# Will this change to a Trainium2 kernel pass its check?

The kernel runs 3 model parts in a row (gemma1b, dsv2, olmo1) on the 8 cores of one Trainium2 chip. It is written with Tile and Bass and kept as a source tree under src/, which a build step joins into one file. The check builds it, runs it in the instruction-level simulator with the race detector on, and compares the outputs with a reference. The source before the change passes.

## The change

~~~diff
--- a/src/common/consts.py
+++ b/src/common/consts.py
@@ -18,15 +18,17 @@
     "turn32": (CONST + 1024, [128, 128], BF16),
     "turn64": (CONST + 1280, [128, 128], BF16),
     "gain": (CONST + 1536, [128, ROWS], F32),
-    "mask1": (CONST + 1920, [128, 384], BF16),
-    "mask2": (CONST + 2688, [128, 2, 256], BF16),
-    "cos2": (CONST + 3712, [128, 256], BF16),
-    "sin2": (CONST + 4224, [128, 256], BF16),
-    "pos": (CONST + 4736, [128, 4], F32),
+    "mask1": (CONST + 1920, [128, 2, 384], BF16),
+    "mask2": (CONST + 3456, [128, 2, 256], BF16),
+    "cos2": (CONST + 4480, [128, 256], BF16),
+    "sin2": (CONST + 4992, [128, 256], BF16),
+    "pos": (CONST + 5504, [128, 6], F32),
     "eps": (CONST + 7424, [128, 4], F32),
     "ones32": (CONST + 7456, [128, 1], F32),
-    "cos1": (CONST + 4768, [128, 48], BF16),
-    "sin1": (CONST + 4864, [128, 48], BF16),
+    "cos1": (CONST + 5536, [128, 48], BF16),
+    "sin1": (CONST + 5632, [128, 48], BF16),
+    "cosq": (CONST + 5728, [128, 192], BF16),
+    "sinq": (CONST + 6112, [128, 192], BF16),
     "y0t": (CONST + 6528, [128, 9, 48], BF16),
 }
 EPS = [1152 * 1e-6, 256 * 1e-6, 2048 * 1e-6, 512 * 1e-6]
--- a/src/common/setup.py
+++ b/src/common/setup.py
@@ -8,8 +8,9 @@
 TEMPS = {
     "grow": (AT, [128, 128], BF16),
     "key1": (AT + 256, [128, 8, 48], I32),
-    "late": (AT + 1792, [128, 384], F32),
+    "late": (AT + 8448, [128, 2, 384], F32),
     "own": (AT + 3328, [128, 2, 128], BF16),
+    "query": (AT + 7424, [128, 2, 2, 128], BF16),
     "turns": (AT + 3840, [128, 256], F32),
     "grow2": (AT + 4864, [128, 128], BF16),
     "key2": (AT + 5120, [128, 8, 32], I32),
@@ -30,7 +31,9 @@
     for i, name in enumerate(("cos", "sin")):
         mine = ins["gemma1b_" + name].rearrange("(j c) d -> c j d", c=8)[bass.ds(pid, 1), :, :]
         nc.sync.dma_start(t.own[:48, i, :], mine.rearrange("o j d -> (o j) d"))
-    nc.sync.dma_start(c.pos[:, 2:4], t.where[:, bass.ds(pid * 2 + 2, 2)])
+        tiles = ins["gemma1b_" + name].rearrange("(s k p) d -> s p k d", s=2, p=96)
+        nc.sync.dma_start(t.query[:96, i, :, :], tiles[bass.ds(pid % 2, 1), :, :, :].rearrange("o p k d -> (o p) k d"))
+    nc.sync.dma_start(c.pos[:, 2:6], t.where[:, bass.ds(pid * 4 + 2, 4)])
 def load_rest(nc, ins, c, t):
     nc.gpsimd.iota(t.key1[:], [[1, 8], [8, 48]], base=0, channel_multiplier=0)
     nc.gpsimd.dma_start(t.turns[:], t.tables[:, 128:384])
@@ -52,7 +55,7 @@
             dve.up(nc.vector.tensor_scalar(c.gain[:, at : at + count], got[:, at - first : at - first + count], added, factor, ALU.add, ALU.mult))
 def fill_first(nc, lanes, arena, c, t):
     b = arena.banks
-    uses = [c.eps, c.ident, c.ones, c.ident32, c.gain, c.cos1, c.sin1, t.grow, t.own, b[0], b[2]]
+    uses = [c.eps, c.ident, c.ones, c.ident32, c.gain, c.cos1, c.sin1, c.cosq, c.sinq, t.grow, t.own, t.query, b[0], b[2]]
     with lanes.section("setup", uses) as s:
         pe, act, dve = s.pe, s.act, s.dve
         nc.vector.memset(c.ones[:], 1.0)
@@ -63,21 +66,27 @@
         rows = pe.up(nc.tensor.transpose(half(b[0])[:, 0:LATER], t.grow[:LATER, :], c.ident[:LATER, :LATER]))
         for i in range(2):
             last = nc.tensor.transpose(half(b[2])[:, 64 * i : 64 * i + 48], t.own[:48, i, :], c.ident[:48, :48])
+            for k in range(2):
+                at = 128 + 192 * i + 96 * k
+                last = nc.tensor.transpose(half(b[2])[:, at : at + 96], t.query[:96, i, k, :], c.ident[:96, :96])
         own = pe.up(last)
         nc.scalar.wait_ge(pe.sem, own)
         nc.scalar.copy(c.cos1[:], half(b[2])[:, 0:48])
-        act.up(nc.scalar.copy(c.sin1[:], half(b[2])[:, 64:112]))
+        nc.scalar.copy(c.sin1[:], half(b[2])[:, 64:112])
+        nc.scalar.copy(c.cosq[:], half(b[2])[:, 128:320])
+        act.up(nc.scalar.copy(c.sinq[:], half(b[2])[:, 320:512]))
         nc.vector.wait_ge(pe.sem, rows)
         gains(nc, dve, c, half(b[0]), 0, LATER)
 def mask(nc, lanes, c, t):
     with lanes.section("setup.mask", [c.mask1, c.pos, t.key1, t.late]) as s:
         dve = s.dve
         key = t.key1[:].rearrange("p c j -> p (c j)")
-        late = dve.up(nc.vector.tensor_scalar(t.late[:], key, c.pos[:, 2:3], None, ALU.is_gt))
-        nc.vector.wait_ge(dve.sem, late)
-        out = dve.up(nc.vector.scalar_tensor_tensor(t.late[:], key, c.pos[:, 3:4], t.late[:], ALU.is_le, ALU.add))
-        nc.vector.wait_ge(dve.sem, out)
-        dve.up(nc.vector.tensor_scalar(c.mask1[:], t.late[:], FAR, None, ALU.mult))
+        for g in range(2):
+            late = dve.up(nc.vector.tensor_scalar(t.late[:, g, :], key, c.pos[:, 2 + 2 * g : 3 + 2 * g], None, ALU.is_gt))
+            nc.vector.wait_ge(dve.sem, late)
+            out = dve.up(nc.vector.scalar_tensor_tensor(t.late[:, g, :], key, c.pos[:, 3 + 2 * g : 4 + 2 * g], t.late[:, g, :], ALU.is_le, ALU.add))
+            nc.vector.wait_ge(dve.sem, out)
+            dve.up(nc.vector.tensor_scalar(c.mask1[:, g, :], t.late[:, g, :], FAR, None, ALU.mult))
 def fill_rest(nc, lanes, arena, c, t):
     b = arena.banks
     uses = [c.ident, c.ones32, c.turn32, c.turn64, c.gain, c.mask2, c.cos2, c.sin2, c.pos, t.turns, t.grow2, t.key2, t.cs2, t.cs2r, b[1], b[3]]
--- a/src/common/tables.py
+++ b/src/common/tables.py
@@ -13,6 +13,8 @@
     p = np.arange(128)
     cols = [8 * (p % 32) + p // 32 + 4 * tile for tile in range(2)]
     for c in range(8):
-        cols += [8 * (p % 48) + c, 8 * (p % 48) + c - 256]
+        for g in range(2):
+            at = 192 * (c % 2) + 8 * (p % 24) + 4 * g + p // 24
+            cols += [at, at - 256]
     return np.stack(cols, axis=1).astype(np.float32)
 
--- a/src/gemma1b/attn_out.py
+++ b/src/gemma1b/attn_out.py
@@ -1,17 +1,25 @@
 from src.common.consts import ALU, GELU, gain
 from src.common import norms
-from src.gemma1b.config import OWN, TILES
+from src.gemma1b.config import HEADS, OWN, TILES, TURN
 def run(env, m):
     nc, lanes, c, b = env.nc, env.lanes, env.c, env.banks
-    uses = [m.sq, m.xg, m.rs, m.t, m.xt, m.x1, m.h2, c.ones, c.gain, c.eps, b[6], b[7], b[5]]
+    uses = [m.ysums, c.ident, m.sq, m.xg, m.rs, m.t, m.xt, m.x1, m.h2, c.ones, c.gain, c.eps, b[6], b[7], b[5]]
     with lanes.section("gemma.attn_out", uses) as s:
         pe, act, dve = s.pe, s.act, s.dve
-        y = b[6][:, : OWN * TILES].rearrange("p (n t) -> p n t", n=TILES)
-        sq = act.up(norms.squares(nc, m.sq[:], y))
+        for i in range(2):
+            for h in range(HEADS):
+                at = TURN * TILES * i
+                last = nc.tensor.matmul(b[6][:, at : at + TURN * TILES], c.ident[:, :], m.ysums[:, 2 * h + i, :, :], start=h == 0, stop=h == HEADS - 1)
+        full = pe.up(last)
+        y = b[6][:, : OWN * TILES].rearrange("p (s n t) -> p n s t", s=2, n=TILES)
+        halves = lambda ap: ap.rearrange("p n (s t) -> p n s t", s=2)
+        nc.scalar.wait_ge(pe.sem, full)
+        sq = act.up(norms.squares(nc, halves(m.sq[:]), y))
         nc.tensor.wait_ge(act.sem, sq)
         total = pe.up(norms.total(nc, c.ones, b[7][:, :OWN], lambda k: m.sq[:, k, :], TILES))
         nc.vector.wait_ge(act.sem, sq)
-        yg = dve.up(nc.vector.tensor_tensor(m.xg[:], y, norms.over_tokens(gain(c, "gemma1b_g_a2"), OWN), ALU.mult))
+        gains = gain(c, "gemma1b_g_a2").unsqueeze(2).unsqueeze(3).to_broadcast([128, TILES, 2, TURN])
+        yg = dve.up(nc.vector.tensor_tensor(halves(m.xg[:]), y, gains, ALU.mult))
         root = norms.root(nc, s, m.rs[:], b[7][:, :OWN], c.eps[:, 0:1], (pe, total))
         nc.vector.wait_ge(act.sem, root)
         nc.vector.wait_ge(dve.sem, yg)
--- a/src/gemma1b/config.py
+++ b/src/gemma1b/config.py
@@ -4,5 +4,6 @@
 FIRST = 32
 HIDDEN = 864
 HIDDEN_TILES = [(m * 128, min(128, HIDDEN - m * 128)) for m in range(7)]
-EPS = 1e-6
+TURN = 24
+QUERIES = 8 * TURN
 
--- a/src/gemma1b/entry.py
+++ b/src/gemma1b/entry.py
@@ -2,12 +2,12 @@
 from src.common import norms
 from src.common.arena import half
 from src.common.consts import ALU, gain
-from src.gemma1b.config import OWN, TILES
+from src.gemma1b.config import OWN, TILES, TURN
 def load(nc, ins, m, pid):
     nc.sync.dma_start(m.xo[:OWN, :], ins["gemma1b_x"].rearrange("(j c) d -> c j d", c=8)[bass.ds(pid, 1), :, :].rearrange("o j d -> (o j) d"))
 def run(env, m):
     nc, lanes, c, b = env.nc, env.lanes, env.c, env.banks
-    with lanes.section("gemma.entry", [m.xo, m.xt, m.sq, m.xg, m.rs, m.ho, c.ident, c.ones, c.gain, c.eps, b[6], b[7]]) as s:
+    with lanes.section("gemma.entry", [m.xo, m.xt, m.sq, m.xg, m.rs, m.hmine, c.ident, c.ones, c.gain, c.eps, b[6], b[7]]) as s:
         pe, act, dve = s.pe, s.act, s.dve
         for k in range(TILES):
             last = nc.tensor.transpose(half(b[6])[:, 48 * k : 48 * k + 48], m.xo[:OWN, 128 * k : 128 * k + 128], c.ident[:OWN, :OWN])
@@ -23,5 +23,10 @@
         root = norms.root(nc, s, m.rs[:], b[7][:, :OWN], c.eps[:, 0:1], (pe, total))
         nc.vector.wait_ge(act.sem, root)
         nc.vector.wait_ge(dve.sem, xg)
-        dve.up(nc.vector.tensor_tensor(m.ho[:], m.xg[:], norms.over_tiles(m.rs[:], TILES), ALU.mult))
+        halves = lambda ap: ap.rearrange("p n (s t) -> p s n t", s=2)
+        for i in range(2):
+            got = dve.up(nc.vector.tensor_tensor(m.hmine[:, i, :, :], halves(m.xg[:])[:, i, :, :], norms.over_tiles(m.rs[:, TURN * i : TURN * i + TURN], TILES), ALU.mult))
+        nc.vector.wait_ge(dve.sem, got)
+        copies = m.hmine[:, 0:2, :, :].rearrange("p s n t -> p (s n t)").unsqueeze(1).to_broadcast([128, 3, 432])
+        dve.up(nc.vector.tensor_copy(m.hmine[:, 2:8, :, :].rearrange("p (r s) n t -> p r (s n t)", r=3), copies))
 
--- a/src/gemma1b/keys.py
+++ b/src/gemma1b/keys.py
@@ -3,17 +3,17 @@
 from src.gemma1b.config import OWN, TILES
 def run(env, m):
     nc, lanes, c, b = env.nc, env.lanes, env.c, env.banks
-    uses = [m.ho, m.wk, m.wv, m.kprod, m.ksq, m.krs, m.kvo, c.ones, c.gain, c.eps, c.cos1, c.sin1, *b[:4]]
+    uses = [m.hmine, m.wk, m.wv, m.kprod, m.ksq, m.krs, m.kvo, c.ones, c.gain, c.eps, c.cos1, c.sin1, *b[:4]]
     with lanes.section("gemma.keys", uses) as s:
         pe, act, dve = s.pe, s.act, s.dve
         ready = []
         for part in range(2):
             for k in range(TILES):
-                last = nc.tensor.matmul(b[part][:, :OWN], m.wk[:, k, 128 * part : 128 * part + 128], m.ho[:, k, :], start=k == 0, stop=k == TILES - 1)
+                last = nc.tensor.matmul(b[part][:, :OWN], m.wk[:, k, 128 * part : 128 * part + 128], m.hmine[:, 0:2, k, :], start=k == 0, stop=k == TILES - 1)
             ready.append(pe.up(last))
         for part in range(2):
             for k in range(TILES):
-                last = nc.tensor.matmul(b[2][:, OWN * part : OWN * part + OWN], m.wv[:, k, 128 * part : 128 * part + 128], m.ho[:, k, :], start=k == 0, stop=k == TILES - 1)
+                last = nc.tensor.matmul(b[2][:, OWN * part : OWN * part + OWN], m.wv[:, k, 128 * part : 128 * part + 128], m.hmine[:, 0:2, k, :], start=k == 0, stop=k == TILES - 1)
         values = pe.up(last)
         lo, hi = b[0][:, :OWN], b[1][:, :OWN]
         prod = lambda i: m.kprod[:, i, :]
--- a/src/gemma1b/layer.py
+++ b/src/gemma1b/layer.py
@@ -1,17 +1,14 @@
-from src.common.stream import columns
 from src.gemma1b.config import HIDDEN_TILES
 def rows(env, name):
     return env.ins["gemma1b_" + name].rearrange("(k p) n -> p k n", p=128)
 def attention_loads(env, m):
-    wq = rows(env, "w_q")
-    singles = [(m.wk, rows(env, "w_k")), (m.wv, rows(env, "w_v")), (m.wq0, wq[:, :, 0:512]), (m.wq1, wq[:, :, 512:1024]), (m.wo, rows(env, "w_o"))]
-    return [[load] for load in singles]
+    return [[(w, rows(env, name))] for w, name in ((m.wk, "w_k"), (m.wv, "w_v"), (m.wq, "w_q"), (m.wo, "w_o"))]
 def lift_loads(env, m):
-    return [columns(m.gate, rows(env, "w_gate"), 3), columns(m.up, rows(env, "w_up"), 3)]
+    return [[(m.gate, rows(env, "w_gate"))], [(m.up, rows(env, "w_up"))]]
 def lower_loads(env, m):
     down = env.ins["gemma1b_w_down"]
     full = len(HIDDEN_TILES) - 1
     tail = HIDDEN_TILES[-1][1]
     body = down[: 128 * full, :].rearrange("(k p) n -> p k n", p=128)
-    return [[*columns(m.down, body, 4, m.down[:, :full, :]), (m.down, down[128 * full :, :], m.down[:tail, full, :])]]
+    return [[(m.down, body, m.down[:, :full, :]), (m.down, down[128 * full :, :], m.down[:tail, full, :])]]
 
--- a/src/gemma1b/mix.py
+++ b/src/gemma1b/mix.py
@@ -1,23 +1,19 @@
-from src.gemma1b.config import HEADS, OWN, TILES
+from src.common import ffn
+from src.gemma1b.config import QUERIES as Q, TILES
 def run(env, m):
-    nc, lanes, c, b = env.nc, env.lanes, env.c, env.banks
-    uses = [m.v, m.pt, m.mix, m.wo, b[4], b[5], b[6]]
-    with lanes.section("gemma.mix", uses) as s:
-        pe, act, dve = s.pe, s.act, s.dve
+    nc, b = env.nc, env.banks
+    with env.lanes.section("gemma.mix", [m.v, m.pt, m.mix, m.wo, m.yhead, b[0], b[1], b[3], *b[4:8]]) as s:
+        ready = []
         for part in range(2):
             for i in range(3):
-                last = nc.tensor.matmul(b[4 + part][:, :192], m.v[:, i, 128 * part : 128 * part + 128], m.pt[:, i, :], start=i == 0, stop=i == 2)
-            pe.up(last)
-        mix = m.mix[:].rearrange("p (h part) t -> p part h t", part=2)
-        views = [b[4 + part][:, :192].rearrange("p (h t) -> p h t", h=HEADS) for part in range(2)]
-        nc.scalar.wait_ge(pe.sem, 1)
-        act.up(nc.scalar.copy(mix[:, 0, :, :], views[0]))
-        nc.vector.wait_ge(pe.sem, 2)
-        dve.up(nc.vector.tensor_copy(mix[:, 1, :, :], views[1]))
-        nc.tensor.wait_ge(act.sem, 1)
-        nc.tensor.wait_ge(dve.sem, 1)
-        for n in range(TILES):
-            for k in range(2 * HEADS):
-                last = nc.tensor.matmul(b[6][:, OWN * n : OWN * n + OWN], m.wo[:, k, 128 * n : 128 * n + 128], m.mix[:, k, :], start=k == 0, stop=k == 2 * HEADS - 1)
-        pe.up(last)
+                last = nc.tensor.matmul(b[part][:, :Q], m.v[:, i, 128 * part : 128 * part + 128], m.pt[:, i, :], start=i == 0, stop=i == 2)
+            full = s.pe.up(last)
+            nc.vector.wait_ge(s.pe.sem, full)
+            ready.append(s.dve.up(nc.vector.tensor_copy(m.mix[:, part, :], b[part][:, :Q])))
+        ffn.lower(
+            nc, s, b[3:8], range(TILES), 2,
+            lambda n, k: m.wo[:, k, 128 * n : 128 * n + 128],
+            lambda k: m.mix[:, k, :], ready,
+            lambda n: m.yhead[:, :, n, :], Q, lambda bank: bank.rearrange("p (c t) -> p c t", c=8),
+        )
 
--- a/src/gemma1b/plan.py
+++ b/src/gemma1b/plan.py
@@ -2,9 +2,8 @@
 TABLE = {
     "wk": (W, [128, 9, 256], BF16),
     "wv": (W + 4608, [128, 9, 256], BF16),
-    "wq0": (W + 9216, [128, 9, 512], BF16),
-    "wq1": (W + 18432, [128, 9, 512], BF16),
-    "wo": (W + 27648, [128, 8, 1152], BF16),
+    "wq": (W + 9216, [128, 9, 256], BF16),
+    "wo": (W + 13824, [128, 2, 1152], BF16),
     "gate": (W + 46080, [128, 9, 864], BF16),
     "up": (W + 61632, [128, 9, 864], BF16),
     "down": (W + 77184, [128, 7, 1152], BF16),
@@ -13,14 +12,15 @@
     "sq": (A + 4032, [128, 9, 48], BF16),
     "xg": (A + 4896, [128, 9, 48], F32),
     "rs": (A + 49600, [128, 48], F32),
-    "ho": (A + 6624, [128, 9, 48], BF16),
-    "kprod": (A + 7488, [128, 4, 48], F32),
-    "ksq": (A + 8256, [128, 2, 48], BF16),
-    "krs": (A + 8448, [128, 48], F32),
-    "kvo": (A + 8640, [128, 4, 48], BF16),
-    "kvall": (A + 9024, [128, 8, 4, 48], BF16),
-    "vt": (A + 12096, [128, 2, 384], BF16),
-    "v": (A + 13632, [128, 3, 256], BF16),
+    "kprod": (A + 6624, [128, 4, 48], F32),
+    "ksq": (A + 7392, [128, 2, 48], BF16),
+    "krs": (A + 7584, [128, 48], F32),
+    "kvo": (A + 7776, [128, 4, 48], BF16),
+    "kvall": (A + 8160, [128, 8, 4, 48], BF16),
+    "hmine": (A + 11232, [128, 8, 9, 24], BF16),
+    "hq": (A + 39712, [128, 8, 9, 24], BF16),
+    "vt": (A + 47008, [128, 2, 384], BF16),
+    "v": (A + 43168, [128, 3, 256], BF16),
     "qprod": (A + 15168, [128, 4, 192], F32),
     "qsq": (A + 18240, [128, 2, 192], BF16),
     "qrs": (A + 19008, [128, 192], F32),
@@ -30,7 +30,9 @@
     "pn": (A + 26688, [128, 2, 384], BF16),
     "pt": (A + 28224, [128, 3, 192], BF16),
     "st": (A + 29376, [128, 16], F32),
-    "mix": (A + 29440, [128, 8, 48], BF16),
+    "mix": (A + 29440, [128, 2, 192], BF16),
+    "yhead": (A + 15168, [128, 8, 9, 24], BF16),
+    "ysums": (A + 20544, [128, 8, 9, 24], BF16),
     "t": (A + 30208, [128, 9, 48], F32),
     "h2": (A + 31936, [128, 9, 48], BF16),
     "x1": (A + 45280, [128, 9, 48], F32),
--- a/src/gemma1b/queries.py
+++ b/src/gemma1b/queries.py
@@ -1,23 +1,20 @@
 from src.common.consts import gain
 from src.common import heads
-from src.gemma1b.config import HEADS, OWN, TILES
+from src.gemma1b.config import QUERIES as Q, TILES
 def run(env, m):
     nc, lanes, c, b = env.nc, env.lanes, env.c, env.banks
-    uses = [m.ho, m.wq0, m.wq1, m.qprod, m.qsq, m.qrs, m.qt, c.ones, c.gain, c.eps, c.cos1, c.sin1, b[5], b[6], b[7]]
+    uses = [m.hq, m.wq, m.qprod, m.qsq, m.qrs, m.qt, c.ones, c.gain, c.eps, c.cosq, c.sinq, b[5], b[6], b[7]]
     with lanes.section("gemma.queries", uses) as s:
         ready = []
         for part in range(2):
-            for h in range(HEADS):
-                w = (m.wq0, m.wq1)[h // 2]
-                at = 256 * (h % 2) + 128 * part
-                for k in range(TILES):
-                    last = nc.tensor.matmul(b[5 + part][:, OWN * h : OWN * h + OWN], w[:, k, at : at + 128], m.ho[:, k, :], start=k == 0, stop=k == TILES - 1)
+            for k in range(TILES):
+                last = nc.tensor.matmul(b[5 + part][:, :Q], m.wq[:, k, 128 * part : 128 * part + 128], m.hq[:, :, k, :], start=k == 0, stop=k == TILES - 1)
             ready.append(s.pe.up(last))
-        lo, hi = b[5][:, :192], b[6][:, :192]
-        view = lambda ap: ap.rearrange("p (h t) -> p h t", h=HEADS)
-        every = lambda ap: ap.unsqueeze(1).to_broadcast([128, HEADS, OWN])
+        lo, hi = b[5][:, :Q], b[6][:, :Q]
+        view = lambda ap: ap.rearrange("p (c t) -> p c t", c=8)
+        order = lambda ap: ap.rearrange("p (t c) -> p c t", c=8)
         counts = heads.squares(nc, s, m.qsq, lo, hi, ready)
-        turned = heads.turn(nc, s, view(lo), view(hi), gain(c, "gemma1b_g_qn"), every(c.cos1[:]), every(c.sin1[:]), lambda i: view(m.qprod[:, i, :]), counts)
-        total = heads.totals(nc, s, c.ones, b[7][:, :192], m.qsq, counts)
-        heads.finish(nc, s, m.qt, lambda i: m.qprod[:, i, :], m.qrs[:], b[7][:, :192], total, turned, c.eps[:, 1:2])
+        turned = heads.turn(nc, s, view(lo), view(hi), gain(c, "gemma1b_g_qn"), order(c.cosq[:]), order(c.sinq[:]), lambda i: view(m.qprod[:, i, :]), counts)
+        total = heads.totals(nc, s, c.ones, b[7][:, :Q], m.qsq, counts)
+        heads.finish(nc, s, m.qt, lambda i: m.qprod[:, i, :], m.qrs[:], b[7][:, :Q], total, turned, c.eps[:, 1:2])
 
--- a/src/gemma1b/scores.py
+++ b/src/gemma1b/scores.py
@@ -16,7 +16,7 @@
         done = []
         for g in range(2):
             st = m.st[:ROWS, 4 * g : 4 * g + 4]
-            done.append(softmax.rows(nc, s, b[g][:ROWS, :384], c.mask1[:ROWS, :], m.sm[:ROWS, g, :], m.p[:ROWS, g, :], m.pn[:ROWS, g, :], st, ready[g]))
+            done.append(softmax.rows(nc, s, b[g][:ROWS, :384], c.mask1[:ROWS, g, :], m.sm[:ROWS, g, :], m.p[:ROWS, g, :], m.pn[:ROWS, g, :], st, ready[g]))
         nc.tensor.wait_ge(dve.sem, packed)
         for i in range(3):
             for part in range(2):
--- a/src/main.py
+++ b/src/main.py
@@ -3,7 +3,9 @@
 ALL = ("core_a", "core_b", "hbm")
 def input_shard_spec():
     columns, rows = (None, ALL), (ALL, None)
+    heads = ("core_a", "core_b")
     return {
+        "gemma1b_w_q": (None, heads), "gemma1b_w_o": (heads, None),
         "gemma1b_w_gate": columns, "gemma1b_w_up": columns, "gemma1b_w_down": rows,
         "dsv2_w_q": columns, "dsv2_w_lift": columns, "dsv2_w_o": rows,
         "dsv2_w_gate": columns, "dsv2_w_up": columns, "dsv2_w_down": rows,
--- a/src/schedule.py
+++ b/src/schedule.py
@@ -73,15 +73,17 @@
     nc.scalar.preload_act_table_set(LOG_EXP)
     setup.fill_first(nc, env.lanes, env.arena, env.c, t)
     g_entry.run(env, g)
-    with Round(tc, [g.kvall[:], g.hall[:]]) as r:
+    with Round(tc, [g.hq[:], g.kvall[:], g.ysums[:], g.hall[:]]) as r:
+        r.scatter(0, g.hmine[:])
         g_keys.run(env, g)
-        r.gather(0, g.kvo[:])
+        r.gather(1, g.kvo[:])
         g_queries.run(env, g)
         setup.mask(nc, env.lanes, env.c, t)
         g_scores.run(env, g)
         g_mix.run(env, g)
+        r.scatter(2, g.yhead[:])
         g_attn_out.run(env, g)
-        r.gather(1, g.h2[:])
+        r.gather(3, g.h2[:])
         setup.fill_rest(nc, env.lanes, env.arena, env.c, t)
 def dsv2_attention(env, d, g):
     nc, tc = env.nc, env.tc
~~~

## Review

Nothing has been printed yet beyond the change itself, which moves gemma1b tiles in src/gemma1b/plan.py and adds two scatters to the gemma Round in src/schedule.py. What does src/schedule.py show about the order of sections, loads, and the places where gemma and dsv2 tiles are laid, and where does Round live?

~~~text
$ cat -n src/schedule.py | sed -n '1,80p'
1	import src.dsv2.attn_out as d_attn_out
2	import src.dsv2.entry as d_entry
3	import src.dsv2.ffn as d_ffn
4	import src.dsv2.fold as d_fold
5	import src.dsv2.keys as d_keys
6	import src.dsv2.latent as d_latent
7	import src.dsv2.layer as d_layer
8	import src.dsv2.mix as d_mix
9	import src.dsv2.output as d_output
10	import src.dsv2.plan as d_plan
11	import src.dsv2.queries as d_queries
12	import src.dsv2.scores as d_scores
13	import src.gemma1b.attn_out as g_attn_out
14	import src.gemma1b.entry as g_entry
15	import src.gemma1b.ffn as g_ffn
16	import src.gemma1b.fold as g_fold
17	import src.gemma1b.keys as g_keys
18	import src.gemma1b.layer as g_layer
19	import src.gemma1b.mix as g_mix
20	import src.gemma1b.output as g_output
21	import src.gemma1b.plan as g_plan
22	import src.gemma1b.queries as g_queries
23	import src.gemma1b.scores as g_scores
24	import src.olmo1.cache as o_cache
25	import src.olmo1.entry as o_entry
26	import src.olmo1.layer as o_layer
27	import src.olmo1.mix as o_mix
28	import src.olmo1.output as o_output
29	import src.olmo1.plan as o_plan
30	import src.olmo1.scores as o_scores
31	import src.olmo1.token as o_token
32	from src.common import setup
33	from src.common.consts import GELU, LOG_EXP, SILU
34	from src.common.env import Env
35	from src.common.exchange import Round, on_rank0
36	def run(tc, ins, outs, stack):
37	    nc = tc.nc
38	    env = Env(tc, ins, stack)
39	    g = env.arena.lay("gemma", g_plan.TABLE)
40	    d = env.arena.lay("dsv2", d_plan.TABLE)
41	    o = env.arena.lay("olmo", o_plan.TABLE)
42	    t = setup.place(nc, env.arena)
43	    with tc.manual_schedule():
44	        gemma_attention(env, g, t)
45	        env.stream.run(g_layer.lower_loads(env, g))
46	        env.stream.run(d_layer.attention_loads(env, d))
47	        g_ffn.first(env, g)
48	        d_ffn.prepare(env, d)
49	        env.stream.run(d_layer.lift_loads(env, d))
50	        dsv2_attention(env, d, g)
51	        with Round(tc, [d.sums[:], d.hall2[:]]) as r:
52	            r.scatter(0, d.part[:])
53	            env.stream.run(o_layer.loads(env, o))
54	            g_fold.run(env, g, second=True)
55	            d_attn_out.run(env, d)
56	            r.gather(1, d.h[:])
57	            o_cache.run(env, o)
58	        store0 = g_output.run(env, g, outs[0])
59	        d_ffn.first(env, d)
60	        y1, store1 = tail(env, d, o, outs)
61	        o_output.clear(env, o)
62	        on_rank0(tc, lambda: (store0(), o_output.residual(env, o, y1), store1()))
63	        o_output.finish(env, o, outs[2])
64	def gemma_attention(env, g, t):
65	    nc, tc = env.nc, env.tc
66	    setup.load_first(nc, env.ins, env.c, t)
67	    setup.load_rest(nc, env.ins, env.c, t)
68	    pid = nc.sync.partition_id()
69	    g_entry.load(nc, env.ins, g, pid)
70	    setup.load_own(nc, env.ins, env.c, t, pid)
71	    env.stream.run(g_layer.attention_loads(env, g))
72	    env.stream.run(g_layer.lift_loads(env, g))
73	    nc.scalar.preload_act_table_set(LOG_EXP)
74	    setup.fill_first(nc, env.lanes, env.arena, env.c, t)
75	    g_entry.run(env, g)
76	    with Round(tc, [g.kvall[:], g.hall[:]]) as r:
77	        g_keys.run(env, g)
78	        r.gather(0, g.kvo[:])
79	        g_queries.run(env, g)
80	        setup.mask(nc, env.lanes, env.c, t)
~~~

src/schedule.py lines 64 to 80 give the gemma order: loads, fill_first, entry, a Round, keys, gather 0, queries, mask. The schedule lines did not show how a Round orders its sends. What do the lines of src/common/exchange.py, named by line 35 of src/schedule.py, show about scatter and gather, their index argument, their semaphores and the order they impose on the destination?

~~~text
$ cat -n src/common/exchange.py | sed -n '1,80p'
1	from concourse import mybir
2	from concourse.libnrt import get_dma_mask_from_physical, logical_to_physical_core_id, PhysicalAddress
3	CHIP = [list(range(8))]
4	class Round:
5	    def __init__(self, tc, into):
6	        self.tc, self.into = tc, into
7	    def __enter__(self):
8	        self.ctx = self.tc.collective(replica_groups=CHIP, shared_outs=self.into, sems=len(self.into))
9	        self.cc = self.ctx.__enter__()
10	        return self
11	    def __exit__(self, *exc):
12	        return self.ctx.__exit__(*exc)
13	    def _send(self, i, mine, **how):
14	        count = self.cc.remote_dma_broadcast_einops(self.into[i], mine, remote_sem=self.cc.sems[i], **how)
15	        self.cc.wait_inc(self.cc.sems[i], count, acquire=[self.into[i]])
16	    def gather(self, i, mine, pattern="R p n t -> S p R n t"):
17	        self._send(i, mine, repeat=pattern)
18	    def scatter(self, i, mine, pattern="R p S n t -> S p R n t"):
19	        self._send(i, mine, rearrange=pattern)
20	def _route(arm, rank):
21	    phys = logical_to_physical_core_id(arm.logical - arm.logical % 8 + rank, arm.node_id_4)
22	    to = PhysicalAddress.from_phys(phys, node_id=arm.node_id_4)
23	    return to.pnc, to.rid, get_dma_mask_from_physical(int(arm) % 128, phys)
24	def to_rank0(tc, every, mine):
25	    nc = tc.nc
26	    nc.sync.dma_start(every[0], mine)
27	    with tc.collective(replica_groups=CHIP, shared_outs=[every[:]], sems=1, stream="rows") as cc:
28	        (arrived,) = cc.sems
29	        for arm in tc.SwitchCoreId(engines=[mybir.EngineType.Pool], n=128):
30	            rank = arm.logical % 8
31	            if rank:
32	                pid, rid, mask = _route(arm, 0)
33	                cc.remote_dma(every[rank], mine, remote_sem=arrived, pid=pid, routing_id=rid, dma_engine_mask=mask)
34	            else:
35	                cc.wait_entry_barrier(synchronizes=[every[:]])
36	                phys = [logical_to_physical_core_id(arm.logical + r, arm.node_id_4) for r in range(8)]
37	                total = sum(get_dma_mask_from_physical(p, phys[0]).bit_count() for p in phys[1:])
38	                cc.wait_inc(arrived, total, acquire=[every[:]])
39	def on_rank0(tc, body):
40	    for arm in tc.SwitchCoreId(engines=[mybir.EngineType.SP], n=128):
41	        if arm.logical % 8 == 0:
42	            body()
~~~

src/common/exchange.py lines 13 to 19 show a single remote semaphore per index and a wait that acquires the destination. Which gemma tiles, by offset, share bytes after the change in src/gemma1b/plan.py?

~~~text
$ cat -n src/gemma1b/plan.py | sed -n '1,70p'
1	from src.common.arena import BF16, F32, WEIGHT as W, WORK as A
2	TABLE = {
3	    "wk": (W, [128, 9, 256], BF16),
4	    "wv": (W + 4608, [128, 9, 256], BF16),
5	    "wq0": (W + 9216, [128, 9, 512], BF16),
6	    "wq1": (W + 18432, [128, 9, 512], BF16),
7	    "wo": (W + 27648, [128, 8, 1152], BF16),
8	    "gate": (W + 46080, [128, 9, 864], BF16),
9	    "up": (W + 61632, [128, 9, 864], BF16),
10	    "down": (W + 77184, [128, 7, 1152], BF16),
11	    "xo": (A, [128, 1152], BF16),
12	    "xt": (A + 2304, [128, 9, 48], F32),
13	    "sq": (A + 4032, [128, 9, 48], BF16),
14	    "xg": (A + 4896, [128, 9, 48], F32),
15	    "rs": (A + 49600, [128, 48], F32),
16	    "ho": (A + 6624, [128, 9, 48], BF16),
17	    "kprod": (A + 7488, [128, 4, 48], F32),
18	    "ksq": (A + 8256, [128, 2, 48], BF16),
19	    "krs": (A + 8448, [128, 48], F32),
20	    "kvo": (A + 8640, [128, 4, 48], BF16),
21	    "kvall": (A + 9024, [128, 8, 4, 48], BF16),
22	    "vt": (A + 12096, [128, 2, 384], BF16),
23	    "v": (A + 13632, [128, 3, 256], BF16),
24	    "qprod": (A + 15168, [128, 4, 192], F32),
25	    "qsq": (A + 18240, [128, 2, 192], BF16),
26	    "qrs": (A + 19008, [128, 192], F32),
27	    "qt": (A + 19776, [128, 2, 192], BF16),
28	    "sm": (A + 20544, [128, 2, 384], F32),
29	    "p": (A + 23616, [128, 2, 384], F32),
30	    "pn": (A + 26688, [128, 2, 384], BF16),
31	    "pt": (A + 28224, [128, 3, 192], BF16),
32	    "st": (A + 29376, [128, 16], F32),
33	    "mix": (A + 29440, [128, 8, 48], BF16),
34	    "t": (A + 30208, [128, 9, 48], F32),
35	    "h2": (A + 31936, [128, 9, 48], BF16),
36	    "x1": (A + 45280, [128, 9, 48], F32),
37	    "hall": (A + 32800, [128, 8, 9, 48], BF16),
38	    "act": (A, [128, 3, 256], F32),
39	    "hida": (A + 3072, [128, 7, 256], BF16),
40	    "hidb": (A + 39712, [128, 7, 128], BF16),
41	    "parta": (A + 6912, [128, 8, 9, 32], BF16),
42	    "partb": (A + 41504, [128, 8, 9, 16], BF16),
43	    "sumsa": (A + 20544, [128, 8, 9, 32], BF16),
44	    "sumsb": (A + 49792, [128, 8, 9, 16], BF16),
45	    "fold": (A + 11520, [128, 9, 32], F32),
46	    "fsq": (A + 12672, [128, 9, 32], BF16),
47	    "nat": (A + 47008, [128, 1152], BF16),
48	}
~~~

ysums at A+20544 lies on sm (A+20544) and p (A+23616), inside one Round: hazard one. Still to be looked at: bank reuse in mix and the waits in attn_out. Where does the library define the collective?

~~~text
$ grep -rnE 'shared_outs|wait_entry_barrier|def remote_dma|def wait_inc|def collective' lib/concourse
(library or docs, not printed)
~~~

The order of readers and writers of sm and p on the local core is still not shown. What do the lines of src/gemma1b/scores.py show of the engines that touch sm, p and pn, and of the banks and uses of that section?

~~~text
$ cat -n src/gemma1b/scores.py | sed -n '1,60p'
1	from src.common.arena import half
2	from src.common import softmax
3	from src.gemma1b.config import OWN
4	ROWS = 2 * OWN
5	def run(env, m):
6	    nc, lanes, c, b = env.nc, env.lanes, env.c, env.banks
7	    uses = [m.qt, m.kvall, m.vt, m.v, m.sm, m.p, m.pn, m.pt, m.st, c.mask1, c.ident, *b[:5]]
8	    with lanes.section("gemma.scores", uses) as s:
9	        pe, act, dve = s.pe, s.act, s.dve
10	        ready = []
11	        for g in range(2):
12	            for part in range(2):
13	                last = nc.tensor.matmul(b[g][:ROWS, :384], m.qt[:, part, ROWS * g : ROWS * g + ROWS], m.kvall[:, :, part, :], start=part == 0, stop=part == 1)
14	            ready.append(pe.up(last))
15	        packed = dve.up(nc.vector.tensor_copy(m.vt[:].rearrange("p n (c t) -> p c n t", c=8), m.kvall[:, :, 2:4, :]))
16	        done = []
17	        for g in range(2):
18	            st = m.st[:ROWS, 4 * g : 4 * g + 4]
19	            done.append(softmax.rows(nc, s, b[g][:ROWS, :384], c.mask1[:ROWS, :], m.sm[:ROWS, g, :], m.p[:ROWS, g, :], m.pn[:ROWS, g, :], st, ready[g]))
20	        nc.tensor.wait_ge(dve.sem, packed)
21	        for i in range(3):
22	            for part in range(2):
23	                last = nc.tensor.transpose(half(b[4])[:, 256 * i + 128 * part : 256 * i + 128 * part + 128], m.vt[:, part, 128 * i : 128 * i + 128], c.ident[:, :])
24	        values = pe.up(last)
25	        nc.scalar.wait_ge(pe.sem, values)
26	        act.up(nc.scalar.copy(m.v[:].rearrange("p i e -> p (i e)"), half(b[4])[:, :768]))
27	        for g in range(2):
28	            nc.tensor.wait_ge(dve.sem, done[g])
29	            for i in range(3):
30	                last = nc.tensor.transpose(half(b[2 + g])[:, ROWS * i : ROWS * i + ROWS], m.pn[:ROWS, g, 128 * i : 128 * i + 128], c.ident[:ROWS, :ROWS])
31	            flipped = pe.up(last)
32	            dst, src = m.pt[:, :, ROWS * g : ROWS * g + ROWS], half(b[2 + g])[:, 0 : 3 * ROWS].rearrange("p (i q) -> p i q", i=3)
33	            if g:
34	                nc.vector.wait_ge(pe.sem, flipped)
35	                dve.up(nc.vector.tensor_copy(dst, src))
36	            else:
37	                nc.scalar.wait_ge(pe.sem, flipped)
38	                act.up(nc.scalar.copy(dst, src))
~~~

scores.py lines 7 and 19 show sm, p and pn listed by the section and handed to softmax.rows, after the Round opens. Besides the peers' writes, the attn_out waits and the banks are still to be looked at. What do the lines of src/gemma1b/attn_out.py show of waits given by a number and of the readers of b[6] after the new sum over ysums?

~~~text
$ cat -n src/gemma1b/attn_out.py | sed -n '1,50p'
1	from src.common.consts import ALU, GELU, gain
2	from src.common import norms
3	from src.gemma1b.config import OWN, TILES
4	def run(env, m):
5	    nc, lanes, c, b = env.nc, env.lanes, env.c, env.banks
6	    uses = [m.sq, m.xg, m.rs, m.t, m.xt, m.x1, m.h2, c.ones, c.gain, c.eps, b[6], b[7], b[5]]
7	    with lanes.section("gemma.attn_out", uses) as s:
8	        pe, act, dve = s.pe, s.act, s.dve
9	        y = b[6][:, : OWN * TILES].rearrange("p (n t) -> p n t", n=TILES)
10	        sq = act.up(norms.squares(nc, m.sq[:], y))
11	        nc.tensor.wait_ge(act.sem, sq)
12	        total = pe.up(norms.total(nc, c.ones, b[7][:, :OWN], lambda k: m.sq[:, k, :], TILES))
13	        nc.vector.wait_ge(act.sem, sq)
14	        yg = dve.up(nc.vector.tensor_tensor(m.xg[:], y, norms.over_tokens(gain(c, "gemma1b_g_a2"), OWN), ALU.mult))
15	        root = norms.root(nc, s, m.rs[:], b[7][:, :OWN], c.eps[:, 0:1], (pe, total))
16	        nc.vector.wait_ge(act.sem, root)
17	        nc.vector.wait_ge(dve.sem, yg)
18	        t = dve.up(nc.vector.tensor_tensor(m.t[:], m.xg[:], norms.over_tiles(m.rs[:], TILES), ALU.mult))
19	        nc.vector.wait_ge(dve.sem, t)
20	        x1 = dve.up(nc.vector.tensor_tensor(m.x1[:], m.xt[:], m.t[:], ALU.add))
21	        nc.scalar.wait_ge(dve.sem, x1)
22	        sq = act.up(norms.squares(nc, m.sq[:], m.x1[:]))
23	        nc.vector.wait_ge(dve.sem, x1)
24	        xg = dve.up(nc.vector.tensor_tensor(m.xg[:], m.x1[:], norms.over_tokens(gain(c, "gemma1b_g_m"), OWN), ALU.mult))
25	        nc.tensor.wait_ge(act.sem, sq)
26	        total = pe.up(norms.total(nc, c.ones, b[5][:, :OWN], lambda k: m.sq[:, k, :], TILES))
27	        root = norms.root(nc, s, m.rs[:], b[5][:, :OWN], c.eps[:, 0:1], (pe, total))
28	        nc.scalar.preload_act_table_set(GELU)
29	        nc.vector.wait_ge(act.sem, root)
30	        nc.vector.wait_ge(dve.sem, xg)
31	        dve.up(nc.vector.tensor_tensor(m.h2[:], m.xg[:], norms.over_tiles(m.rs[:], TILES), ALU.mult))
~~~

The library grep pointed to lib/concourse/tile.py lines 692 to 1108 for the collective's fields and wait_inc. Where in tile.py is the entry signal given its release of shared_outs?

~~~text
$ grep -rnE 'self\.shared_outs|shared_outs=|\*shared_outs|barrier_signals|in shared_outs|``shared_outs``' lib/concourse/tile.py
(library or docs, not printed)
~~~

The mixer now calls ffn.lower from src/common; its signature and its waits are not yet shown. What do the lines of that function show of the banks, the ready counts and the engines that copy out?

~~~text
$ grep -rnE . src/common/ffn.py
1:from src.common.consts import ALU
2:def lift(nc, s, banks, tiles, depth, gate, up, moving, act_fn, act, hidden, columns):
3:    pe, sc, dve = s.pe, s.act, s.dve
4:    ring, counts = len(banks), []
5:    for i, (m, rows) in enumerate(tiles):
6:        bank = banks[i % ring]
7:        if i >= ring:
8:            nc.tensor.wait_ge(dve.sem, counts[i - ring])
9:        for at, w in ((0, gate), (256, up)):
10:            for k in range(depth):
11:                last = nc.tensor.matmul(bank[: w(m, k).shape[-1], at : at + columns], w(m, k), moving(k), start=k == 0, stop=k == depth - 1)
12:        full = pe.up(last)
13:        nc.scalar.wait_ge(pe.sem, full)
14:        if i >= ring:
15:            nc.scalar.wait_ge(dve.sem, counts[i - ring])
16:        lit = sc.up(nc.scalar.activation(act(i % ring)[:rows, :columns], bank[:rows, :columns], act_fn))
17:        nc.vector.wait_ge(sc.sem, lit)
18:        counts.append(dve.up(nc.vector.tensor_tensor(hidden(m), act(i % ring)[:rows, :columns], bank[:rows, 256 : 256 + columns], ALU.mult)))
19:    return counts
20:def lower(nc, s, banks, outs, depth, down, hidden, ready, out, columns, view):
21:    pe, sc, dve = s.pe, s.act, s.dve
22:    ring, freed = len(banks), []
23:    for i, n in enumerate(outs):
24:        bank = banks[i % ring]
25:        if i >= ring:
26:            line, count = freed[i - ring]
27:            nc.tensor.wait_ge(line.sem, count)
28:        for k in range(depth):
29:            if i == 0 and ready:
30:                nc.tensor.wait_ge(dve.sem, ready[k])
31:            last = nc.tensor.matmul(bank[:, :columns], down(n, k), hidden(k), start=k == 0, stop=k == depth - 1)
32:        full = pe.up(last)
33:        if i % 2:
34:            nc.vector.wait_ge(pe.sem, full)
35:            freed.append((dve, dve.up(nc.vector.tensor_copy(out(n), view(bank[:, :columns])))))
36:        else:
37:            nc.scalar.wait_ge(pe.sem, full)
38:            freed.append((sc, sc.up(nc.scalar.copy(out(n), view(bank[:, :columns])))))
39:def fold(nc, pe, ident, bank, parts, columns):
40:    for r in range(8):
(42 lines in all)
~~~

ffn.py lines 20 to 38 wait for the old reader before a bank is reused, so the mixer's ring of five banks is guarded. The tile.py grep pointed to lines 2429 to 2528 for the signal. Which accesses do lines 2425 to 2504 order with the entry signal?

~~~text
$ cat -n lib/concourse/tile.py | sed -n '2425,2504p'
(library or docs, not printed)
~~~

The description of the shared buffers precedes that code, as the same grep showed at line 2342. What do lines 2336 to 2424 of tile.py state about local use of a shared out between the entry and the arrival?

~~~text
$ cat -n lib/concourse/tile.py | sed -n '2336,2415p'
(library or docs, not printed)
~~~

tile.py lines 2480 to 2487 release shared_outs with the entry signal on groups that are not HBM pairs, and the diff of src/schedule.py opens the Round ahead of scores. The heaviest hazard is ysums over sm and p. Which engines write and read sm and p in softmax.rows, in lines 1 to 40 of src/common/softmax.py, and does any of them wait for a peer?

~~~text
$ cat -n src/common/softmax.py | sed -n '1,40p'
1	from src.common.consts import ACT, ALU
2	LOW = -3.0e38
3	def rows(nc, s, bank, mask, masked, p, normed, st, ready, scale=1.0):
4	    act, dve = s.act, s.dve
5	    nc.vector.wait_ge(s.pe.sem, ready)
6	    top = dve.up(nc.vector.tensor_tensor_reduce(masked, bank, mask, 1.0, LOW, ALU.add, ALU.max, st[:, 0:1]))
7	    nc.vector.wait_ge(dve.sem, top)
8	    top = dve.up(nc.vector.tensor_scalar(st[:, 1:2], st[:, 0:1], -scale, None, ALU.mult))
9	    nc.scalar.wait_ge(dve.sem, top)
10	    got = act.up(nc.scalar.activation(p, masked, ACT.Exp, bias=st[:, 1:2], scale=scale, accum_out=st[:, 2:3]))
11	    nc.vector.wait_ge(act.sem, got)
12	    inv = dve.up(nc.vector.reciprocal(st[:, 3:4], st[:, 2:3]))
13	    nc.vector.wait_ge(dve.sem, inv)
14	    return dve.up(nc.vector.tensor_scalar(normed, p, st[:, 3:4], None, ALU.mult))
~~~

softmax.py lines 6, 10 and 14 answer: VectorE writes sm, ScalarE reads sm and writes p, VectorE reads p, with waits on the section's own semaphores and none on a peer.

## Verdict

1. The change adds ysums (A+20544, 8 x 9 x 24 x 2 = 3456 bytes, to A+24000) to the gemma Round's destinations. It covers sm (A+20544 to A+23616) and the first 384 bytes of p. The old Round received kvall and hall, which overlap neither.
2. The entry signal releases shared_outs (tile.py 2480-2487) when the Round opens, before g_scores.
3. softmax.py lines 6, 10 and 14 then write and read sm and p, with waits on local semaphores.
4. A peer sends yhead after its own mix. That needs this core's kvo, which is sent before this core's scores, so it does not show that this core has finished with sm and p. The slot-2 wait_inc orders local accesses after arrival, not the peer's write. No later handshake stands between, so a fast peer can write ysums during local softmax: a data race.
5. ffn.lower lines 25-27 guard the mixer's bank reuse. attn_out has no literal counts; its new full wait precedes the squares, and the vector read follows through sq.

Forecast: data race.

## The check

~~~text
tile_stack_gemma1b_dsv2_olmo1.py: 49 modules, 1451 lines
E   concourse.bass_interp.WorkerRaceCondition: Worker process crashed during simulation: 1 (exit code 1), 2 (exit code 1), 3 (exit code 1), 4 (exit code 1), 5 (exit code 1), 6 (exit code 1), 7 (exit code 1), 8 (exit code 1)
E   Worker 1 raised bass_rust.RaceCondition: Multi-core race on timed_kernel/gemma_ysums_144: prior op issued by core 0, current op issued by core 3 (detected on core 0)
E   WRITE(timed_kernel/gemma_ysums_144) without proper synchronization with prior op READ(timed_kernel/gemma_sm_137) which is core 0 Activation instruction #24, but this WRITE is only synchronized with core 0 Activation instructions through #19.
E   Prior Instruction I-525 : ACT Activation wait:S[DMAHOSTGEN0_88]>=16 out=[dt.float32@timed_kernel/gemma_p_138_set:[[768, 96], [1, 384]], dt.float32@timed_kernel/gemma_st_141_set+2:[[16, 96], [1, 1]]] in=[dt.float32@timed_kernel/gemma_sm_137_set:[[768, 96], [1, 384]], dt.float32@timed_kernel/gemma_st_141_set+1:[[16, 96], [1, 1]], 1, 0] func=ActivationFunctionType.Exp  update:S[lane_act1]++1 layer=timed_kernel
E   Current Instruction I-621 :  PL RemoteDMABroadcastHostgenTriggerAnt wait:S[DMAHOSTGEN1_88]>=16 out=[dt.bfloat16@timed_kernel/gemma_ysums_144_set:[[1728, 128], [1, 1728]]] in=[dt.bfloat16@timed_kernel/gemma_yhead_143_set:[[1728, 128], [1, 1728]]] contiguous_bytes=432 remote_sem=127 remote_sem_name=collective_2_88 local_sem_update=SyncUpdate(sync_type='semaphore', id=153, ant_name='DMAHOSTGEN3_88', update_mode='sem-add-imm', update_value=16, update_reg=None) src_stride_d=432 src_stride_i=262144 src_stride_j=0 dst_stride_s=432 dst_stride_i=262144 dst_stride_j=0 dim_i=128 dim_j=1 dst_shared=False cce=0 cce_dtype=0 replica_group_size=8 port_peer_only=False  layer=timed_kernel
E   Prior READ AP: PhysicalAccessPattern(ap=[[768, 96], [1, 384]], offset=0, dtype=dt.float32, dynamic_ap_info=None, memref='timed_kernel/gemma_sm_137', memsetref='timed_kernel/gemma_sm_137_set', shape_register=None, bass_ap=None)
E   Current WRITE AP: PhysicalAccessPattern(ap=[[1728, 128], [1, 216]], offset=648, dtype=dt.bfloat16, dynamic_ap_info=None, memref='timed_kernel/gemma_ysums_144', memsetref='timed_kernel/gemma_ysums_144_set', shape_register=None, bass_ap=None)
E   Shadow view of prior READ:282
E   Shadow view of current WRITE:379
E   Prior Instruction Traceback:
E     File "test_sim_stack_gemma1b_dsv2_olmo1.py", line 1161, in test_tile_stack_gemma1b_dsv2_olmo1
E       _rtest()
E     File "test_sim_stack_gemma1b_dsv2_olmo1.py", line 867, in test_tile_stack_gemma1b_dsv2_olmo1
E       _ret = tile_stack_gemma1b_dsv2_olmo1_kernel(tc, ins, outs)
E     File "src/main.py:17, in tile_stack_gemma1b_dsv2_olmo1_kernel
E       schedule__run(tc, {name: ap for name, ap in ins.items()}, outs, stack)
E     File "src/schedule.py:44, in schedule__run
E       schedule__gemma_attention(env, g, t)
E     File "src/schedule.py:82, in schedule__gemma_attention
E       gemma1b_scores__run(env, g)
E     File "src/gemma1b/scores.py:19, in gemma1b_scores__run
E       done.append(common_softmax__rows(nc, s, b[g][:gemma1b_scores__ROWS, :384], c.mask1[:gemma1b_scores__ROWS, g, :], m.sm[:gemma1b_scores__ROWS, g, :], m.p[:gemma1b_scores__ROWS, g, :], m.pn[:gemma1b_scores__ROWS, g, :], st, ready[g]))
E     File "src/common/softmax.py:10, in common_softmax__rows
E       got = act.up(nc.scalar.activation(p, masked, common_consts__ACT.Exp, bias=st[:, 1:2], scale=scale, accum_out=st[:, 2:3]))
E   Current Instruction Traceback:
E     File "test_sim_stack_gemma1b_dsv2_olmo1.py", line 1161, in test_tile_stack_gemma1b_dsv2_olmo1
E       _rtest()
E     File "test_sim_stack_gemma1b_dsv2_olmo1.py", line 867, in test_tile_stack_gemma1b_dsv2_olmo1
E       _ret = tile_stack_gemma1b_dsv2_olmo1_kernel(tc, ins, outs)
E     File "src/main.py:17, in tile_stack_gemma1b_dsv2_olmo1_kernel
E       schedule__run(tc, {name: ap for name, ap in ins.items()}, outs, stack)
E     File "src/schedule.py:44, in schedule__run
E       schedule__gemma_attention(env, g, t)
E     File "src/schedule.py:84, in schedule__gemma_attention
E       r.scatter(2, g.yhead[:])
E     File "src/common/exchange.py:19, in scatter
E       self._send(i, mine, rearrange=pattern)
E     File "src/common/exchange.py:14, in _send
E       count = self.cc.remote_dma_broadcast_einops(self.into[i], mine, remote_sem=self.cc.sems[i], **how)
E     File "concourse/tile.py", line 989, in remote_dma_broadcast_einops
E     File "concourse/bass.py", line 830, in remote_dma_broadcast_einops
E   (The other workers' errors are in this exception's `raised`, and on stderr.)
1 failed
~~~

## Finding the cause

The message names ysums written by core 3's scatter over core 0's Exp read of sm, as the softmax lines allow. Which tiles of src/dsv2/plan.py are placed at WORK offsets, so that a range free during the gemma Round, such as A+49792 onward above rs, can be judged against the dsv2 plan?

~~~text
$ grep -rnE '": \((A|WORK|[A-Z]+)( \+ [0-9]+)?, \[' src/dsv2/plan.py
3:    "wkv": (W + 93312, [128, 16, 576], BF16),
4:    "wq": (W + 111744, [128, 16, 384], BF16),
5:    "lift": (W + 124032, [128, 4, 512], BF16),
6:    "wo": (W + 128128, [128, 2, 2048], BF16),
7:    "gu": (W, [128, 21984], BF16),
8:    "down": (W + 43968, [128, 6, 2048], BF16),
9:    "wqr": (W + 144512, [128, 16, 128], BF16),
10:    "wkr": (A + 25152, [128, 16, 128], BF16),
11:    "hall": (W + 136320, [128, 8, 16, 32], BF16),
12:    "xg": (A + 13280, [128, 16, 32], F32),
13:    "sq": (A + 15328, [128, 16, 32], BF16),
14:    "lv": (A + 13280, [128, 4, 256], BF16),
15:    "h": (A + 16352, [128, 16, 32], BF16),
16:    "rs": (A + 17376, [128, 32], F32),
17:    "lat": (A + 17504, [128, 5, 32], BF16),
18:    "latg": (A + 17824, [128, 4, 32], F32),
19:    "lsq": (A + 18336, [128, 4, 32], BF16),
20:    "lrs": (A + 18592, [128, 32], F32),
21:    "mix": (A + 18720, [128, 2, 256], BF16),
22:    "latall": (A + 29920, [128, 8, 5, 32], BF16),
23:    "q": (A + 32480, [128, 3, 256], BF16),
24:    "kn": (A + 34016, [128, 2, 256], BF16),
25:    "kr": (A + 35040, [128, 2, 256], BF16),
26:    "v": (A + 36064, [128, 2, 256], BF16),
27:    "t": (A + 47008, [128, 2, 256], F32),
28:    "sm": (W + 144512, [128, 4, 256], F32),
29:    "st": (A + 53888, [128, 16], F32),
30:    "p": (W + 136320, [128, 4, 256], F32),
31:    "pn": (W + 140416, [128, 4, 256], BF16),
32:    "pt": (W + 142464, [128, 2, 2, 256], BF16),
33:    "part": (A + 37088, [128, 8, 16, 32], BF16),
34:    "sums": (A + 22848, [128, 8, 16, 32], BF16),
35:    "x1": (A + 32480, [128, 16, 32], F32),
36:    "hall2": (A + 3328, [128, 8, 16, 32], BF16),
37:    "act": (A + 34560, [128, 3, 208], F32),
38:    "hida": (A + 19744, [128, 6, 48], BF16),
39:    "hidb": (A + 20736, [128, 6, 208], BF16),
40:    "parta": (A + 23232, [128, 8, 16, 6], BF16),
41:    "sumsa": (A + 24768, [128, 8, 16, 6], BF16),
42:    "partb": (A + 37920, [128, 8, 16, 26], BF16),
(43 lines in all)
~~~

The olmo plan is the other neighbour of that range. Which olmo tiles, by offset, lie at WORK offsets from 49792 up to 53248, or start low enough to reach them?

~~~text
$ grep -rnE '": \(|import|^[A-Z]+ = ' src/olmo1/plan.py
1:from src.common.arena import BF16, F32, WEIGHT as W, WORK as A
2:TABLE = {
3:    "k": (W + 68544, [128, 96, 128], BF16),
4:    "v": (W + 93120, [128, 96, 128], BF16),
5:    "wq": (W + 117696, [128, 16, 256], BF16),
6:    "wk": (W + 125888, [128, 16, 256], BF16),
7:    "wv": (W + 134080, [128, 16, 256], BF16),
8:    "wo": (W + 142272, [128, 16, 256], BF16),
9:    "mean": (A + 11520, [128, 6], F32),
10:    "cen": (A + 11552, [128, 16, 6], F32),
11:    "cg": (A + 11936, [128, 16, 6], F32),
12:    "sq": (A + 12320, [128, 16, 6], BF16),
13:    "rs": (A + 12512, [128, 8], F32),
14:    "h": (A + 12544, [128, 16, 6], BF16),
15:    "hall": (A + 13280, [128, 8, 16, 6], BF16),
16:    "qk": (A + 14816, [128, 192], BF16),
17:    "turned": (A + 15200, [128, 192], F32),
18:    "qr": (A + 15968, [128, 192], BF16),
19:    "vt": (A + 16352, [128, 96], F32),
20:    "prod": (A + 16736, [128, 96], F32),
21:    "s": (A + 17120, [128, 96], F32),
22:    "st": (A + 17504, [128, 16], F32),
23:    "p": (A + 17568, [128, 128], F32),
24:    "pn": (A + 18080, [128, 128], BF16),
25:    "pt": (A + 18336, [128, 96], BF16),
26:    "new": (A + 18528, [128, 128], F32),
27:    "t": (A + 19040, [128, 96], F32),
28:    "mix": (A + 19424, [128, 2, 48], BF16),
29:    "mixall": (A + 52256, [128, 8, 2, 48], BF16),
30:    "y": (A + 11520, [128, 256], BF16),
31:    "x": (A + 30400, [128, 2048], BF16),
32:    "yall": (A + 3328, [128, 8, 256], BF16),
33:    "out": (A + 7424, [128, 2048], BF16),
~~~

The rest of the schedule decides when neighbours of that range come alive. What do lines 64 to 128 of src/schedule.py, now the changed kernel, show of the later Rounds and of the tiles used before attn_out has read ysums?

~~~text
$ cat -n src/schedule.py | sed -n '64,128p'
64	def gemma_attention(env, g, t):
65	    nc, tc = env.nc, env.tc
66	    setup.load_first(nc, env.ins, env.c, t)
67	    setup.load_rest(nc, env.ins, env.c, t)
68	    pid = nc.sync.partition_id()
69	    g_entry.load(nc, env.ins, g, pid)
70	    setup.load_own(nc, env.ins, env.c, t, pid)
71	    env.stream.run(g_layer.attention_loads(env, g))
72	    env.stream.run(g_layer.lift_loads(env, g))
73	    nc.scalar.preload_act_table_set(LOG_EXP)
74	    setup.fill_first(nc, env.lanes, env.arena, env.c, t)
75	    g_entry.run(env, g)
76	    with Round(tc, [g.hq[:], g.kvall[:], g.ysums[:], g.hall[:]]) as r:
77	        r.scatter(0, g.hmine[:])
78	        g_keys.run(env, g)
79	        r.gather(1, g.kvo[:])
80	        g_queries.run(env, g)
81	        setup.mask(nc, env.lanes, env.c, t)
82	        g_scores.run(env, g)
83	        g_mix.run(env, g)
84	        r.scatter(2, g.yhead[:])
85	        g_attn_out.run(env, g)
86	        r.gather(3, g.h2[:])
87	        setup.fill_rest(nc, env.lanes, env.arena, env.c, t)
88	def dsv2_attention(env, d, g):
89	    nc, tc = env.nc, env.tc
90	    with Round(tc, [g.sumsa[:], d.hall[:], d.latall[:], g.sumsb[:]]) as r:
91	        r.scatter(0, g.parta[:])
92	        d_layer.pack(env, d)
93	        nc.scalar.preload_act_table_set(GELU)
94	        g_ffn.lift_piece(env, g, 0, 4)
95	        nc.scalar.preload_act_table_set(LOG_EXP)
96	        g_fold.run(env, g, second=False)
97	        d_entry.run(env, d)
98	        r.gather(1, d.h[:])
99	        d_latent.run(env, d)
100	        r.gather(2, d.lat[:])
101	        nc.scalar.preload_act_table_set(GELU)
102	        g_ffn.lift_piece(env, g, 4, 7)
103	        nc.scalar.preload_act_table_set(LOG_EXP)
104	        g_ffn.lower_piece(env, g, 0, 9)
105	        r.scatter(3, g.partb[:])
106	        d_queries.run(env, d)
107	        d_ffn.prepare_lower(env, d)
108	        env.stream.run(d_layer.lower_loads(env, d))
109	        d_keys.run(env, d)
110	    d_scores.run(env, d)
111	    d_mix.run(env, d)
112	def tail(env, d, o, outs):
113	    nc, tc = env.nc, env.tc
114	    with Round(tc, [d.sumsa[:], o.hall[:], o.mixall[:], d.sumsb[:]]) as r:
115	        r.scatter(0, d.parta[:])
116	        nc.scalar.preload_act_table_set(SILU)
117	        d_ffn.lift_piece(env, d, 0, 2)
118	        nc.scalar.preload_act_table_set(LOG_EXP)
119	        d_fold.run(env, d, second=False)
120	        o_entry.run(env, o, d.y1t)
121	        r.gather(1, o.h[:])
122	        nc.scalar.preload_act_table_set(SILU)
123	        d_ffn.lift_piece(env, d, 2, 6)
124	        nc.scalar.preload_act_table_set(LOG_EXP)
125	        o_token.run(env, o)
126	        d_ffn.lower_piece(env, d, 0, 4)
127	        o_scores.run(env, o)
128	        o_mix.run(env, o)
~~~

sumsb lies at A+49792 in the gemma plan and would share bytes with a moved ysums. Where in src/ are sumsb, sumsa, hq and ysums used, so that the Round that receives sumsb can be placed after the last reader of ysums?

~~~text
$ grep -rnE 'sumsb|sumsa|\.ysums|\.hq\b|Round\(' src
src/olmo1/output.py:20:    with Round(tc, [m.yall[:SEQS, :, :]]) as r:
src/gemma1b/queries.py:6:    uses = [m.hq, m.wq, m.qprod, m.qsq, m.qrs, m.qt, c.ones, c.gain, c.eps, c.cosq, c.sinq, b[5], b[6], b[7]]
src/gemma1b/queries.py:11:                last = nc.tensor.matmul(b[5 + part][:, :Q], m.wq[:, k, 128 * part : 128 * part + 128], m.hq[:, :, k, :], start=k == 0, stop=k == TILES - 1)
src/gemma1b/plan.py:45:    "sumsa": (A + 20544, [128, 8, 9, 32], BF16),
src/gemma1b/plan.py:46:    "sumsb": (A + 49792, [128, 8, 9, 16], BF16),
src/gemma1b/fold.py:8:    sums = m.sumsb if second else m.sumsa
src/gemma1b/attn_out.py:6:    uses = [m.ysums, c.ident, m.sq, m.xg, m.rs, m.t, m.xt, m.x1, m.h2, c.ones, c.gain, c.eps, b[6], b[7], b[5]]
src/gemma1b/attn_out.py:12:                last = nc.tensor.matmul(b[6][:, at : at + TURN * TILES], c.ident[:, :], m.ysums[:, 2 * h + i, :, :], start=h == 0, stop=h == HEADS - 1)
src/schedule.py:51:        with Round(tc, [d.sums[:], d.hall2[:]]) as r:
src/schedule.py:76:    with Round(tc, [g.hq[:], g.kvall[:], g.ysums[:], g.hall[:]]) as r:
src/schedule.py:90:    with Round(tc, [g.sumsa[:], d.hall[:], d.latall[:], g.sumsb[:]]) as r:
src/schedule.py:114:    with Round(tc, [d.sumsa[:], o.hall[:], o.mixall[:], d.sumsb[:]]) as r:
src/dsv2/plan.py:41:    "sumsa": (A + 24768, [128, 8, 16, 6], BF16),
src/dsv2/plan.py:43:    "sumsb": (A + 44576, [128, 8, 16, 26], BF16),
src/dsv2/fold.py:8:    sums = m.sumsb if second else m.sumsa
~~~

The grep answers that sumsb is a destination of the second Round (schedule.py line 90), opened after attn_out reads ysums. Among the lines printed of the plans, gemma sumsb, dsv2 sumsb and olmo mixall have bytes between A+49792 and A+53248 (the dsv2 listing was cut short); dsv2 sumsb and mixall belong to the Round at line 114. Does the check pass with ysums moved there?

The message names a write of gemma_ysums on core 0, issued by core 3, against core 0's ScalarE Exp in softmax.py line 10, which reads gemma_sm. The change put ysums at A+20544, the address of sm, and listed it in the Round at schedule.py line 76. The entry signal releases ysums when that Round opens, before g_scores at line 82. Core 3 needs core 0's kvo, sent at line 79, and its own mix before line 84 sends yhead; nothing it waits for comes after core 0's softmax. The detector finds the write synchronized with core 0's Activation instructions through #19, while the Exp is #24. The line of the change that set it off is the ysums entry in src/gemma1b/plan.py.

~~~diff
--- a/src/gemma1b/plan.py
+++ b/src/gemma1b/plan.py
@@ -32,7 +32,7 @@
     "st": (A + 29376, [128, 16], F32),
     "mix": (A + 29440, [128, 2, 192], BF16),
     "yhead": (A + 15168, [128, 8, 9, 24], BF16),
-    "ysums": (A + 20544, [128, 8, 9, 24], BF16),
+    "ysums": (A + 49792, [128, 8, 9, 24], BF16),
     "t": (A + 30208, [128, 9, 48], F32),
     "h2": (A + 31936, [128, 9, 48], BF16),
     "x1": (A + 45280, [128, 9, 48], F32),
~~~

The race between ysums and sm is likely gone, since A+49792 to A+53248 starts at the end of rs and the plans that were read place no tile of the first Round there. The check likely passes; a second fault of the change hidden behind this race remains possible.

~~~text
tile_stack_gemma1b_dsv2_olmo1.py: 49 modules, 1451 lines
Relative error of output 0 in the simulator: 5.047e-03
Relative error of output 1 in the simulator: 6.667e-03
Relative error of output 2 in the simulator: 7.552e-03
1 passed
~~~

## Why

The change laid ysums at A+20544 in src/gemma1b/plan.py, on the bytes of sm and the start of p, and made it a destination of the Round in gemma_attention, which opens before g_scores. Core 3's scatter of yhead needs core 0's kvo, sent before those scores, but nothing that shows core 0's softmax done. The race detector found core 3's write of ysums synchronized with core 0's Activation instructions only through #19, while the Exp that reads sm (src/common/softmax.py line 10) is #24. Moving only ysums to A+49792 made the check pass; the runs do not isolate the overlap with p. In the gemma Round, a destination on bytes that local softmax used between opening and arrival failed, while destinations apart from the bytes its sections used in that span held.

Read before the verdict: src/schedule.py:1-80, src/common/exchange.py:1-80, src/gemma1b/plan.py:1-70, src/gemma1b/scores.py:1-60, src/gemma1b/attn_out.py:1-50, lib/concourse/tile.py:2425-2504, lib/concourse/tile.py:2336-2415, src/common/softmax.py:1-40.
